# Will this change to a Trainium2 kernel pass its check?

The kernel runs 3 model parts in a row (persimmon, moonl, qwen317) on the 8 cores of one Trainium2 chip. It is written with Tile and Bass and kept as a source tree under src/, which a build step joins into one file. The check builds it, runs it in the instruction-level simulator with the race detector on, and compares the outputs with a reference. The source before the change passes.

## The change

~~~diff
--- a/src/common/consts.py
+++ b/src/common/consts.py
@@ -22,10 +22,12 @@
         for name, n in vectors:
             small(ctx, self.raw[:, self.at[name] : self.at[name] + n], ctx.ins[name].rearrange("(p k) -> p k", p=P), queue)
         return lambda: ctx.nc.vector.tensor_copy(self.vec[:, first : first + count], self.raw[:, first : first + count])
+    def log_and_exp(self, ctx):
+        ctx.nc.scalar.preload_act_table_set("natural_log_exp_and_others")
     def first(self, ctx):
         nc = ctx.nc
         self.widen_first = self._load(ctx, FIRST, "gpsimd")
-        nc.scalar.preload_act_table_set("natural_log_exp_and_others")
+        self.log_and_exp(ctx)
         nc.gpsimd.memset(self.ident[:], 1.0)
         nc.gpsimd.affine_select(self.ident[:], self.ident[:], pattern=[[-1, P]], compare_op=ALU.is_equal,
                                 fill=0.0, base=0, channel_multiplier=1)
--- a/src/common/places.py
+++ b/src/common/places.py
@@ -43,7 +43,7 @@
     "m_part": (3, A + 55, A + 58), "m_arrived": (3, A, A + 3, A + 6, A + 16, A + 19), "m_y1": (3, W + 116),
 }
 QWEN = {
-    "k_past": (4, W + 106.5, W + 110.5, W + 84, A + 10), "v_past": (16, W),
+    "k_past": (4, A + 10, W + 106.5, W + 84, W + 110.5), "v_past": (16, W),
     "q_kT": (8, W + 16, A + 24), "q_w_qkv": (16, W + 60), "q_w_o": (8, W + 76),
     "q_sums": (1 / 32, A + 61), "q_sq": (1, A + 22.5), "q_n": (4, W + 119), "q_hT_own": (0.5, W + 123), "q_hT": (4, W + 24),
     "q_h": (4, W + 31), "q_part": (1, W + 35), "q_arrived": (8, W + 36), "q_y2": (1, W + 44), "q_one": (0.125, W + 45),
--- a/src/common/types.py
+++ b/src/common/types.py
@@ -4,6 +4,7 @@
 ACT = mybir.ActivationFunctionType
 ALU = mybir.AluOpType
 AX = mybir.AxisListType
+ENGINES = {mybir.EngineType.PE, mybir.EngineType.Activation, mybir.EngineType.DVE}
 CORES = 8
 GROUP = [list(range(CORES))]
 P = 128
--- a/src/moonl/down.py
+++ b/src/moonl/down.py
@@ -1,7 +1,7 @@
 from src.common.arena import Banks
 from src.common.exchange import Exchange
 from src.common.pipeline import Pipeline
-from src.common.types import ALU, BF, F32, OWN, P
+from src.common.types import ALU, BF, ENGINES, F32, OWN, P
 from src.moonl import config as c
 ORDER = (4, 0, 1, 2, 3)
 def tile(ctx, plan, i, pipe, ring):
@@ -29,19 +29,23 @@
         ctx.nc.vector.tensor_tensor(plan.y[lo:hi, a : a + 512], y[lo:hi, :], plan.x3[lo:hi, a : a + 512], ALU.add)
         if done:
             done(a // 512)
-def run(ctx, plan, done, take):
+def run(ctx, plan, squares, normed, send):
     plan.arrived = {i: ctx.tile("m_arrived", [P, c.WIDTH], BF) for i in ORDER}
     plan.y = ctx.tile("m_y1", [c.MY_TOKENS, c.WIDTH], BF)
     pipe, ring, sums = Pipeline(ctx, "m_down"), Banks(ctx, "m_down", range(6)), Banks(ctx, "m_sum", [6, 7])
-    def send(ex, i, part):
+    def scatter(ex, i, part):
         ex.scatter(plan.arrived[i][:], part[:], "R (S j) f -> S (R j) f", j=OWN)
-    with Exchange(ctx, [plan.arrived[ORDER[0]][:]], "m_first") as ex:
-        send(ex, ORDER[0], tile(ctx, plan, ORDER[0], pipe, ring))
-    parts = [tile(ctx, plan, i, pipe, ring) for i in ORDER[1:3]]
-    collect(ctx, plan, ORDER[:1], sums, done)
-    take()
-    with Exchange(ctx, [plan.arrived[i][:] for i in ORDER[1:]], "m_down") as ex:
-        for n, i in enumerate(ORDER[1:]):
-            send(ex, i, parts[n] if n < 2 else tile(ctx, plan, i, pipe, ring))
-    collect(ctx, plan, ORDER[1:], sums)
+    first, *rest = ORDER
+    with ctx.tc.manual_schedule(engines=ENGINES):
+        with Exchange(ctx, [plan.arrived[first][:]], "m_first") as ex:
+            scatter(ex, first, tile(ctx, plan, first, pipe, ring))
+        parts = [tile(ctx, plan, rest[0], pipe, ring)]
+        collect(ctx, plan, [first], sums, squares)
+        normed()
+        parts.append(tile(ctx, plan, rest[1], pipe, ring))
+        send()
+        with Exchange(ctx, [plan.arrived[i][:] for i in rest], "m_down") as ex:
+            for n, i in enumerate(rest):
+                scatter(ex, i, parts[n] if n < 2 else tile(ctx, plan, i, pipe, ring))
+    collect(ctx, plan, rest, sums)
 
--- a/src/persimmon/down.py
+++ b/src/persimmon/down.py
@@ -1,8 +1,7 @@
-from concourse import mybir
 from src.common.arena import Banks
 from src.common.exchange import Exchange
 from src.common.pipeline import Pipeline
-from src.common.types import ALU, BF, CORES, F32, OWN, P
+from src.common.types import ALU, BF, CORES, ENGINES, F32, OWN, P
 from src.persimmon import config as c
 CHUNKS = c.WIDTH // 512
 HALVES = ((0, 1, 2, 3), (4, 5))
@@ -33,7 +32,7 @@
         if a >= 0:
             collect(ctx, plan, a, sums)
             done(a)
-    with Exchange(ctx, [t[:] for t in plan.arrived], "down") as ex, ctx.tc.manual_schedule(engines={mybir.EngineType.PE}):
+    with Exchange(ctx, [t[:] for t in plan.arrived], "down") as ex, ctx.tc.manual_schedule(engines=ENGINES):
         for a in range(CHUNKS):
             part = ctx.tile("part", [P, c.TILES, 512], BF)
             section(ctx, plan, a, HALVES[0], part, pipe, ring)
--- a/src/qwen317/take.py
+++ b/src/qwen317/take.py
@@ -8,15 +8,17 @@
         plan.sums = ctx.tile("q_sums", [P, 8], F32)
     sq = ctx.tile("q_sq", [P, 512], BF)
     ctx.nc.scalar.activation(sq[OWN, :], y1[OWN, 512 * a : 512 * a + 512], ACT.Square, accum_out=plan.sums[OWN, a : a + 1])
-def send(ctx, plan, y1):
+def normed(ctx, plan, y1):
     nc, s = ctx.nc, plan.sums
     nc.vector.scalar_tensor_tensor(s[OWN, 3:4], s[OWN, 0:1], 2.0, s[OWN, 1:2], ALU.mult, ALU.add)
     nc.vector.tensor_tensor(s[OWN, 4:5], s[OWN, 3:4], s[OWN, 2:3], ALU.add)
     norms.inverse_root(ctx, s[OWN, 5:6], s[OWN, 4:5], c.EPS, 1.0 / c.WIDTH, OWN)
-    n = ctx.tile("q_n", [P, c.WIDTH], BF)
+    n = plan.n = ctx.tile("q_n", [P, c.WIDTH], BF)
     nc.vector.tensor_scalar_mul(n[OWN, : c.BEFORE], y1[OWN, :], s[OWN, 5:6])
     nc.vector.tensor_copy(n[OWN, c.BEFORE :], n[OWN, : c.WIDTH - c.BEFORE])
-    spread, ps = n[OWN, :].rearrange("t (p k) -> t k p", k=c.KT), Banks(ctx, "q_hT", [7]).next([P, c.KT, c.BATCH], BF)
+def send(ctx, plan):
+    nc = ctx.nc
+    spread, ps = plan.n[OWN, :].rearrange("t (p k) -> t k p", k=c.KT), Banks(ctx, "q_hT", [7]).next([P, c.KT, c.BATCH], BF)
     for k in range(c.KT):
         nc.tensor.transpose(ps[:, k, :], spread[:, k, :], ctx.const.ident[OWN, OWN])
     own, plan.hT = ctx.tile("q_hT_own", [P, c.KT * c.BATCH], BF), ctx.tile("q_hT", [P, CORES, c.KT * c.BATCH], BF)
--- a/src/schedule.py
+++ b/src/schedule.py
@@ -73,7 +73,7 @@
     m_oproj.run(ctx, plan)
     ctx.stage()
     ring = Banks(ctx, "kT", [2, 3])
-    for quarter in range(4):
+    for quarter in (0, 1):
         q_loads.turn_keys(ctx, after, quarter, keys[quarter], ring)
     q_loads.gain(ctx, after, plan.hg_arrived)
     ctx.stream.hold(plan.hg_arrived)
@@ -81,7 +81,11 @@
     m_up.run(ctx, plan)
     exchange.publish(ctx, 0, plan.y0[:], p.TILES, plan.hg_arrived)
     ctx.stage()
-    m_down.run(ctx, plan, lambda a: take.squares(ctx, after, plan.y, a), lambda: take.send(ctx, after, plan.y))
+    ctx.const.log_and_exp(ctx)
+    m_down.run(ctx, plan, lambda a: take.squares(ctx, after, plan.y, a), lambda: take.normed(ctx, after, plan.y),
+               lambda: take.send(ctx, after))
+    for quarter in (2, 3):
+        q_loads.turn_keys(ctx, after, quarter, keys[quarter], ring)
 def qwen(ctx, before, plan):
     out.begin(ctx, plan, before.y)
     take.copies(ctx, plan)
~~~

## Review

The change moves key turning for quarters 2 and 3 after m_down, reorders k_past places, and widens manual_schedule to three engines. The question here: in which order does src/schedule.py run the stages, and where are the key tiles made?

~~~text
$ cat -n src/schedule.py | sed -n '1,80p'
1	from src.common import exchange
2	from src.common.arena import Banks
3	from src.moonl import attention as m_attention
4	from src.moonl import config as m
5	from src.moonl import down as m_down
6	from src.moonl import latent
7	from src.moonl import loads as m_loads
8	from src.moonl import oproj as m_oproj
9	from src.moonl import query
10	from src.moonl import up as m_up
11	from src.moonl.plan import Plan as Moonl
12	from src.persimmon import attention, down, heads, ln1, ln2, loads, oproj, up
13	from src.persimmon import config as p
14	from src.persimmon.plan import Plan as Persimmon
15	from src.qwen317 import attention as q_attention
16	from src.qwen317 import heads as q_heads
17	from src.qwen317 import loads as q_loads
18	from src.qwen317 import out, take
19	from src.qwen317.plan import Plan as Qwen
20	def persimmon(ctx, plan, after):
21	    loads.x(ctx, plan, (0,))
22	    loads.qkv(ctx, plan)
23	    own = loads.own_rows(ctx, plan)
24	    ctx.stream.hold(own)
25	    loads.x(ctx, plan, (1, 2, 3, 4, 5))
26	    ctx.const.first(ctx)
27	    loads.biases(ctx, plan)
28	    heads.load_tables(ctx, plan, own)
29	    ctx.const.rest(ctx)
30	    attention.run(ctx, plan, oproj.begin(ctx, plan))
31	    loads.up(ctx, plan)
32	    loads.down(ctx, plan)
33	    ctx.stage()
34	    ctx.const.blocks(ctx)
35	    oproj.run(ctx, plan)
36	    ln2.run(ctx, plan)
37	    ctx.stream.hold(plan.hg_arrived)
38	    m_loads.q(ctx, after)
39	    up.run(ctx, plan)
40	    m_loads.lift(ctx, after)
41	    ctx.stage()
42	    m_loads.tables(ctx, after)
43	    q_loads.masks(ctx, later := Qwen())
44	    q_loads.tables(ctx, later)
45	    finish = down.run(ctx, plan, lambda a: moonl_begins(ctx, plan, after, a), lambda a: load_ahead(ctx, plan, after, a))
46	    ctx.stage()
47	    return finish, later
48	def load_ahead(ctx, before, plan, a):
49	    if a:
50	        ctx.stream.hold(before.sent[a])
51	        m_loads.o(ctx, plan, a - 1)
52	    if a == 1:
53	        m_loads.turn_lift(ctx, plan)
54	def moonl_begins(ctx, before, plan, a):
55	    plan.y0 = before.y
56	    if a < latent.CHUNKS:
57	        latent.squares(ctx, plan, a)
58	    if a == latent.CHUNKS - 1:
59	        latent.norm(ctx, plan)
60	def moonl(ctx, plan, after, finish_before):
61	    latent.turn_own(ctx, plan)
62	    latent.project(ctx, plan)
63	    query.run(ctx, plan)
64	    finish_before()
65	    ctx.stream.hold(plan.lat_arrived)
66	    keys = [q_loads.keys(ctx, quarter) for quarter in range(4)]
67	    m_loads.mlp(ctx, plan)
68	    q_loads.weights(ctx, after)
69	    latent.turn_all(ctx, plan)
70	    m_attention.run(ctx, plan)
71	    m_attention.lift(ctx, plan)
72	    ctx.stage()
73	    m_oproj.run(ctx, plan)
74	    ctx.stage()
75	    ring = Banks(ctx, "kT", [2, 3])
76	    for quarter in range(4):
77	        q_loads.turn_keys(ctx, after, quarter, keys[quarter], ring)
78	    q_loads.gain(ctx, after, plan.hg_arrived)
79	    ctx.stream.hold(plan.hg_arrived)
80	    q_loads.values(ctx, after)
~~~

The last lines showed the order: four key quarters loaded at line 66, turned at lines 76 and 77 with banks 2 and 3. The question here: what tiles do keys and turn_keys make, and who writes them?

~~~text
$ cat -n src/qwen317/loads.py | sed -n '1,80p'
1	import concourse.bass as bass
2	from src.common import evac, order
3	from src.common.arena import Banks
4	from src.common.stream import small
5	from src.common.types import ALU, BF, F32, OWN, P
6	from src.qwen317 import config as c
7	def weights(ctx, plan):
8	    plan.w_qkv = ctx.tile("q_w_qkv", [P, c.KT, 512], BF)
9	    plan.w_o = ctx.tile("q_w_o", [P, c.HEADS_A_KEY, c.WIDTH], BF)
10	    ctx.stream.load(plan.w_qkv, *((plan.w_qkv[:, :, lo:hi], ctx.ins[f"qwen317_w_{name}"].rearrange("(p k) c -> p k c", p=P))
11	                                  for name, lo, hi in (("q", 0, 256), ("k", 256, 384), ("v", 384, 512))))
12	    ctx.stream.rows(plan.w_o, ctx.ins["qwen317_w_o"], order="(k p) c -> p k c")
13	def cache(ctx, name):
14	    return ctx.ins[f"qwen317_{name}_past"].rearrange("b h (p s) e -> p b (h s) e", s=c.ST)
15	def values(ctx, plan):
16	    plan.v_past = ctx.tile("v_past", [P, c.BATCH, c.ST, c.HEAD], BF)
17	    ctx.stream.load(plan.v_past, *((plan.v_past[:, b : b + 8], cache(ctx, "v")[:, b : b + 8]) for b in (0, 8)))
18	def keys(ctx, quarter):
19	    k_past = ctx.tile("k_past", [P, 4, c.ST, c.HEAD], BF)
20	    ctx.stream.load(k_past, (k_past[:], cache(ctx, "k")[:, 4 * quarter : 4 * quarter + 4]))
21	    return k_past
22	def turn_keys(ctx, plan, quarter, k_past, ring):
23	    if quarter == 0:
24	        plan.kT = [ctx.tile("q_kT", [P, 8, c.PAST], BF) for _ in range(2)]
25	    for b in range(0, 4, 2):
26	        ps = ring.next([P, 2, c.PAST], BF)
27	        for a in range(2):
28	            for s in range(c.ST):
29	                ctx.nc.tensor.transpose(ps[:, a, 128 * s : 128 * s + 128], k_past[:, b + a, s, :], ctx.const.ident[:])
30	        at = 4 * (quarter % 2) + b
31	        evac.copy(ctx, plan.kT[quarter // 2][:, at : at + 2, :], ps[:])
32	def masks(ctx, plan):
33	    g = ctx.nc.gpsimd
34	    plan.of_batch, plan.source = ctx.tile("of_batch", [P, c.BATCH, c.PAIR], BF), ctx.tile("source", [P, c.PAIR], BF)
35	    plan.own_row, plan.head = ctx.tile("own_row", [P, c.PAIR], BF), ctx.tile("head", [P, 2], F32)
36	    def where(tile, pattern, base, row, op=ALU.is_equal, fill=0.0):
37	        g.affine_select(tile, tile, pattern=pattern, compare_op=op, fill=fill, base=base, channel_multiplier=row)
38	    g.memset(plan.of_batch[:], 1.0)
39	    for d in range(c.HEADS_A_KEY):
40	        where(plan.of_batch[:, :, 16 * d : 16 * d + 16], [[1, 16], [-1, 16]], 0, 0)
41	    g.memset(plan.source[:], 0.0)
42	    pid, rows = ctx.nc.sync.partition_id(), slice(OWN * c.SOURCE, OWN * c.SOURCE + OWN)
43	    small(ctx, plan.source[64:80, :OWN], ctx.const.ident[rows, bass.ds(pid * OWN, OWN)], "sync")
44	    g.memset(plan.own_row[:], 0.0)
45	    by_four = plan.own_row[:].rearrange("p (d e f) -> p d e f", d=2, f=4)
46	    for n in range(c.GROUPS):
47	        where(by_four[:, :, :, n], [[-16, 2], [-4, 4]], -33 * n, 1, ALU.not_equal, 1.0)
48	    g.memset(plan.head[:], 0.0)
49	    for n in range(c.ROWS // 16):
50	        block = ctx.tile("head_block", [P, 1], F32)
51	        g.memset(block[:], 1.0)
52	        where(block[:], [[0, 1]], -16 * n, 1, ALU.is_ge)
53	        where(block[:], [[0, 1]], 16 * n + 15, -1, ALU.is_ge)
54	        g.tensor_tensor(plan.head[:, n % 2 : n % 2 + 1], plan.head[:, n % 2 : n % 2 + 1], block[:], ALU.add)
55	def tables(ctx, plan):
56	    nc = ctx.nc
57	    plan.table = ctx.tile("q_table", [c.ROWS, 2, 2, c.HEAD], F32)
58	    raw = ctx.tile("q_raw", [c.ROWS, 4, c.HEAD], BF)
59	    for n, name in enumerate(("cos", "sin")):
60	        for half in range(2):
61	            small(ctx, raw[:, n, 64 * half : 64 * half + 64], ctx.ins[f"qwen317_{name}"].broadcast_to([c.ROWS, 64]), "gpsimd")
62	    for n, name in enumerate(("g_qn", "g_kn")):
63	        small(ctx, raw[:, 2 + n, :], ctx.ins[f"qwen317_{name}"].unsqueeze(0).broadcast_to([c.ROWS, c.HEAD]), "gpsimd")
64	    for n, factor in enumerate((c.SCALE, 1.0)):
65	        nc.vector.scalar_tensor_tensor(plan.table[:, n, 0, :], raw[:, 0, :], factor, raw[:, 2 + n, :], ALU.mult, ALU.mult)
66	        for half in range(2):
67	            lo, other = 64 * half, 64 - 64 * half
68	            nc.vector.scalar_tensor_tensor(plan.table[:, n, 1, lo : lo + 64], raw[:, 1, lo : lo + 64], factor * (2 * half - 1),
69	                                           raw[:, 2 + n, other : other + 64], ALU.mult, ALU.mult)
70	def gain(ctx, plan, behind):
71	    for k in range(c.KT):
72	        mul = ctx.nc.vector.tensor_scalar_mul(plan.w_qkv[:, k, :], plan.w_qkv[:, k, :], ctx.const.col("qwen317_g_a", k))
73	        order.after(ctx, mul, behind, "DVE takes the norm before ahead of this")
~~~

The question here: at which places do k_past, the key tiles and the m_ tiles lie?

~~~text
$ cat -n src/common/places.py | sed -n '1,80p'
1	SBUF_KB = 207.5
2	W, A = 16.5, 145.0
3	def _const(byte, size):
4	    return (size / 1024, byte / 1024)
5	CONST = {
6	    "ident": _const(0, 256), "mask": _const(256, 256), "ones": _const(512, 256), "pick": _const(768, 32),
7	    "vec": _const(800, 480), "eps": (32 / 1024, 1280 / 1024, 1312 / 1024), "own16": _const(1344, 32), "own": _const(1376, 192),
8	    "source": _const(9248, 64), "vec_rows": _const(1632, 256), "vec_raw": _const(1888, 256), "pick_i": _const(2848, 1152),
9	    "stats": (160 / 1024, *((2144 + 160 * i) / 1024 for i in range(4))),
10	    "rows": _const(4000, 4096),
11	    "x_own": _const(8096, 4096),
12	    "q_raw": _const(8096, 1024), "own_row": _const(9120, 64), "head": _const(9184, 32), "head_block": _const(9216, 32),
13	    "table": _const(12192, 3072), "swing": _const(15264, 1536),
14	    "m_turn_k": _const(12192, 512), "m_turn_q": _const(12704, 512), "m_cs": _const(13216, 256),
15	    "q_table": _const(13472, 2048), "of_batch": _const(15520, 1024),
16	}
17	PERSIMMON = {
18	    "w_qkv_in": (24, W + 24), "w_qkv": (24, W),
19	    "w_o": (16, *(W + 24 + 16 * a for a in range(4))),
20	    "w_up": (16, *(W + 88.5 + 16 * m for m in range(2))),
21	    "w_down": (8, W, W + 8, W + 16, W + 120.5),
22	    "h": (24, A), "b_qkv": (1.5, A + 59.5), "bias": (1.5, W + 124.5), "moments": (1 / 32, A + 56.5), "first_moments": (1 / 32, A + 56.625), "all_moments": (1 / 16, A + 56.75), "b_col": (1, A + 57),
23	    "x": (4, *(W + 88.5 + 4 * i for i in range(6))), "n1": (4, *(W + 112.5 + 4 * i for i in range(3))),
24	    "qT": (6, A + 24), "kT": (3, A + 30), "v": (3, A + 33), "sq": (2, A + 36), "qn": (2, A + 38, A + 40), "turned": (1, A + 42, A + 43),
25	    "tmp": (2, A + 44), "p": (1.5, A + 47, A + 48.5, A + 50), "pT": (1.5, A + 51.5, A + 53, A + 54.5),
26	    "one": (1 / 32, *(A + 56 + i / 32 for i in range(16))), "mix_out": (3, A + 56.5), "mix_in": (3, A + 59.5),
27	    "cs": (0.5, A + 46), "gains": (0.5, A + 46.5),
28	    "x1": (8, A + 24), "n2": (4, A + 32), "h2": (3, A + 36), "h2_all": (9, A, A + 3, A + 9, A + 15),
29	    "hid": (12, A + 39), "relu": (1.5, A + 51, A + 52.5, A + 54), "y0": (4, A + 51),
30	    "part": (6, A + 56, A + 32), "arrived": (6, *(A + 6 * a for a in range(4))),
31	}
32	MOONL = {
33	    "m_w_q": (54, W + 24), "m_w_kv": (10.5, W + 78),
34	    "m_w_lift": (18, W + 88.5), "m_w_kT": (9, W + 106.5),
35	    "m_w_o": (12, W, W + 12, A + 39),
36	    "m_w_gu": (24, W + 24), "m_w_down": (12, W + 48),
37	    "m_n1": (3, W + 115.5), "m_h": (2, W + 118.5), "m_lat_own": (1, W + 120.5), "m_lat": (5, A), "m_latT": (5, A + 5),
38	    "m_qT": (2, A + 10), "m_rot": (1.5, A + 12), "m_t1": (3, A + 13.5), "m_t2": (3, W + 121.5), "m_rotT": (1, W + 124.5),
39	    "m_qL": (5.75, A + 32), "m_p": (1.25, A + 56, A + 57.25, A + 58.5), "m_pT": (2, A + 18, A + 20), "m_mixL": (5.75, A + 24),
40	    "m_mixT": (2, A + 30), "m_one": (1 / 32, *(A + 55 + i / 32 for i in range(16))), "m_sq": (1, A + 38),
41	    "m_x3": (6, A + 32), "m_n3": (3, A + 39), "m_h3": (2, A + 42), "m_h3_all": (7.5, W + 88.5, W + 91, W + 96),
42	    "m_hid": (5, A + 44), "m_th": (1.25, A + 10, A + 11.25), "m_gate": (1.25, A + 12.5, A + 13.75),
43	    "m_part": (3, A + 55, A + 58), "m_arrived": (3, A, A + 3, A + 6, A + 16, A + 19), "m_y1": (3, W + 116),
44	}
45	QWEN = {
46	    "k_past": (4, W + 106.5, W + 110.5, W + 84, A + 10), "v_past": (16, W),
47	    "q_kT": (8, W + 16, A + 24), "q_w_qkv": (16, W + 60), "q_w_o": (8, W + 76),
48	    "q_sums": (1 / 32, A + 61), "q_sq": (1, A + 22.5), "q_n": (4, W + 119), "q_hT_own": (0.5, W + 123), "q_hT": (4, W + 24),
49	    "q_h": (4, W + 31), "q_part": (1, W + 35), "q_arrived": (8, W + 36), "q_y2": (1, W + 44), "q_one": (0.125, W + 45),
50	    "q_qk": (1, W + 45.125), "q_u": (1, W + 46.125), "q_t": (1, W + 47.125), "q_sq2": (1, W + 48.125), "q_qkv": (0.75, W + 49.125),
51	    "q_qm": (1, W + 50), "q_p": (1, W + 51), "q_pT": (1, W + 52), "q_dot": (0.5, W + 53), "q_fresh": (0.0625, W + 53.5),
52	    "q_mix": (0.125, W + 53.625),
53	}
54	PLACES = CONST | PERSIMMON | MOONL | QWEN
~~~

turn_keys reads k_past on the tensor engine and evac.copy writes q_kT; places puts k_past at four addresses, with A+10 also under m_qT, m_rot, m_t1, m_th and m_gate. The places lines gave offsets but not the order in which k_past quarters take them. The question here: how does src/common/arena.py choose a place and a bank?

~~~text
$ cat -n src/common/arena.py | sed -n '1,80p'
1	from contextlib import ExitStack
2	from src.common.places import PLACES, SBUF_KB
3	KB = 1024
4	BANK = 2 * KB
5	SIZE = {"bfloat16": 2, "float32": 4}
6	class Arena:
7	    def __init__(self, tc):
8	        self.stack, self.count, self.turns = ExitStack(), 0, {}
9	        self.sb = self.stack.enter_context(tc.sbuf_pool(name="arena", bufs=1))
10	        self.ps = self.stack.enter_context(tc.psum_pool(name="banks", bufs=1))
11	    def _tag(self, name):
12	        self.count += 1
13	        return f"{name}_{self.count}"
14	    def tile(self, name, shape, dtype):
15	        size, *slots = PLACES[name]
16	        turn = self.turns[name] = self.turns.get(name, -1) + 1
17	        offset, need = int(slots[turn % len(slots)] * KB), SIZE[dtype.name]
18	        for n in shape[1:]:
19	            need *= n
20	        assert need <= size * KB and offset + need <= SBUF_KB * KB and offset % 32 == 0, (name, need, size, offset)
21	        return self.sb.tile(shape, dtype, name=name, tag=self._tag(name), offset=offset)
22	    def bank(self, name, shape, dtype, bank):
23	        return self.ps.tile(shape, dtype, name=name, tag=self._tag(name), offset=bank * BANK)
24	    def close(self):
25	        self.stack.close()
26	class Banks:
27	    def __init__(self, ctx, name, banks):
28	        self.mem, self.name, self.banks, self.turn = ctx.mem, name, list(banks), 0
29	    def next(self, shape, dtype):
30	        bank = self.banks[self.turn % len(self.banks)]
31	        self.turn += 1
32	        return self.mem.bank(self.name, shape, dtype, bank)
~~~

Arena takes slots in turn, so quarter 0 moves to A+10, quarter 1 to W+106.5 and quarter 3 to W+110.5, while quarter 2 stays at W+84. The diff shows only parts of the moonl down loop. The question here: what do tile and collect in src/moonl/down.py issue?

~~~text
$ cat -n src/moonl/down.py | sed -n '1,60p'
1	from src.common.arena import Banks
2	from src.common.exchange import Exchange
3	from src.common.pipeline import Pipeline
4	from src.common.types import ALU, BF, F32, OWN, P
5	from src.moonl import config as c
6	ORDER = (4, 0, 1, 2, 3)
7	def tile(ctx, plan, i, pipe, ring):
8	    nc, part, banks = ctx.nc, ctx.tile("m_part", [P, c.WIDTH], BF), [ring.next([P, 512], F32) for _ in range(c.WIDTH // 512)]
9	    with pipe.section() as s:
10	        for a, y in enumerate(banks):
11	            cols = slice(512 * a, 512 * a + 512)
12	            for k in range(c.HT):
13	                last = nc.tensor.matmul(y[:], plan.hid[:, k, i].rearrange("p r j -> p (r j)"), plan.w_down[:, k, cols],
14	                                        start=k == 0, stop=k == c.HT - 1)
15	            engine = ("act", "dve")[(a + i) % 2]
16	            s.wait(engine, "full", s.add("full", last))
17	            s.add(engine, nc.scalar.mul(part[:, cols], y[:], 0.5) if engine == "act" else nc.vector.tensor_scalar_mul(part[:, cols], y[:], 0.5))
18	        s.finish([plan.hid, plan.w_down], "full")
19	        s.finish([part, *banks], "act", "dve")
20	    return part
21	def collect(ctx, plan, tiles, ring, done=None):
22	    n = c.MY_TOKENS
23	    lo, hi = OWN * min(tiles), OWN * (max(tiles) + 1)
24	    for a in range(0, c.WIDTH, 512):
25	        y = ring.next([n, 512], F32)
26	        for t, i in enumerate(tiles):
27	            ctx.nc.tensor.matmul(y[:], ctx.const.pick_i[:, i, :n], plan.arrived[i][:, a : a + 512], start=t == 0,
28	                                 stop=t == len(tiles) - 1)
29	        ctx.nc.vector.tensor_tensor(plan.y[lo:hi, a : a + 512], y[lo:hi, :], plan.x3[lo:hi, a : a + 512], ALU.add)
30	        if done:
31	            done(a // 512)
32	def run(ctx, plan, done, take):
33	    plan.arrived = {i: ctx.tile("m_arrived", [P, c.WIDTH], BF) for i in ORDER}
34	    plan.y = ctx.tile("m_y1", [c.MY_TOKENS, c.WIDTH], BF)
35	    pipe, ring, sums = Pipeline(ctx, "m_down"), Banks(ctx, "m_down", range(6)), Banks(ctx, "m_sum", [6, 7])
36	    def send(ex, i, part):
37	        ex.scatter(plan.arrived[i][:], part[:], "R (S j) f -> S (R j) f", j=OWN)
38	    with Exchange(ctx, [plan.arrived[ORDER[0]][:]], "m_first") as ex:
39	        send(ex, ORDER[0], tile(ctx, plan, ORDER[0], pipe, ring))
40	    parts = [tile(ctx, plan, i, pipe, ring) for i in ORDER[1:3]]
41	    collect(ctx, plan, ORDER[:1], sums, done)
42	    take()
43	    with Exchange(ctx, [plan.arrived[i][:] for i in ORDER[1:]], "m_down") as ex:
44	        for n, i in enumerate(ORDER[1:]):
45	            send(ex, i, parts[n] if n < 2 else tile(ctx, plan, i, pipe, ring))
46	    collect(ctx, plan, ORDER[1:], sums)
~~~

The moonl tile lines showed ACT and DVE multiplies by 0.5 inside pipeline sections; collect adds on DVE outside them. The diff widens the manual schedule of persimmon down from PE to three engines. The question here: what stands inside that block?

~~~text
$ cat -n src/persimmon/down.py | sed -n '1,60p'
1	from concourse import mybir
2	from src.common.arena import Banks
3	from src.common.exchange import Exchange
4	from src.common.pipeline import Pipeline
5	from src.common.types import ALU, BF, CORES, F32, OWN, P
6	from src.persimmon import config as c
7	CHUNKS = c.WIDTH // 512
8	HALVES = ((0, 1, 2, 3), (4, 5))
9	def section(ctx, plan, a, tiles, part, pipe, ring):
10	    nc, banks = ctx.nc, [ring.next([P, 512], F32) for _ in tiles]
11	    with pipe.section() as s:
12	        for i, y in zip(tiles, banks):
13	            for k in range(c.HT):
14	                last = nc.tensor.matmul(y[:], plan.hid[:, k, i].rearrange("p r j -> p (r j)"), plan.w_down[a][:, k, :],
15	                                        start=k == 0, stop=k == c.HT - 1)
16	            engine, copy = (("act", nc.scalar.copy), ("dve", nc.vector.tensor_copy))[i % 2]
17	            s.wait(engine, "full", s.add("full", last))
18	            s.add(engine, copy(part[:, i, :], y[:]))
19	        s.finish([plan.hid, plan.w_down[a]], "full")
20	        s.finish([part, *banks], "act", "dve")
21	def collect(ctx, plan, a, ring):
22	    nc, n, cols = ctx.nc, c.MY_TOKENS, slice(512 * a, 512 * a + 512)
23	    y = ring.next([n, 512], F32)
24	    nc.tensor.matmul(y[:], ctx.const.ones[64:65, :n], plan.rows[64:65, cols], start=True, stop=False)
25	    for i in range(c.TILES):
26	        nc.tensor.matmul(y[:], ctx.const.pick_i[:, i, :], plan.arrived[a][:, i, :], start=False, stop=i == c.TILES - 1)
27	    nc.vector.tensor_tensor(plan.y[:, cols], y[:], plan.x1[:, cols], ALU.add)
28	def run(ctx, plan, done, after):
29	    plan.sent, plan.arrived = [], [ctx.tile("arrived", [P, c.TILES, 512], BF) for _ in range(CHUNKS)]
30	    plan.y = ctx.tile("y0", [c.MY_TOKENS, c.WIDTH], BF)
31	    pipe, ring, sums = Pipeline(ctx, "down"), Banks(ctx, "down", range(6)), Banks(ctx, "sum", [6])
32	    def finish(a):
33	        if a >= 0:
34	            collect(ctx, plan, a, sums)
35	            done(a)
36	    with Exchange(ctx, [t[:] for t in plan.arrived], "down") as ex, ctx.tc.manual_schedule(engines={mybir.EngineType.PE}):
37	        for a in range(CHUNKS):
38	            part = ctx.tile("part", [P, c.TILES, 512], BF)
39	            section(ctx, plan, a, HALVES[0], part, pipe, ring)
40	            finish(a - 1)
41	            section(ctx, plan, a, HALVES[1], part, pipe, ring)
42	            plan.sent.append(ex.scatter(plan.arrived[a][:], part[:], "R (S j) i f -> S (R j) i f", j=OWN))
43	            after(a)
44	    return lambda: finish(CHUNKS - 1)
~~~

The persimmon block holds sections, collect, done and after, whose PE, ACT and DVE instructions the wider engine set would pin. Hazards: engine order in that block, late readers of W+84, W+110.5 and A+24, banks 2 and 3 late. The question here: what do squares and send in src/qwen317/take.py touch?

~~~text
$ cat -n src/qwen317/take.py | sed -n '1,30p'
1	from src.common import exchange, norms
2	from src.common.arena import Banks
3	from src.common.types import ACT, ALU, BF, CORES, F32, P
4	from src.qwen317 import config as c
5	OWN = slice(64, 80)
6	def squares(ctx, plan, y1, a):
7	    if a == 0:
8	        plan.sums = ctx.tile("q_sums", [P, 8], F32)
9	    sq = ctx.tile("q_sq", [P, 512], BF)
10	    ctx.nc.scalar.activation(sq[OWN, :], y1[OWN, 512 * a : 512 * a + 512], ACT.Square, accum_out=plan.sums[OWN, a : a + 1])
11	def send(ctx, plan, y1):
12	    nc, s = ctx.nc, plan.sums
13	    nc.vector.scalar_tensor_tensor(s[OWN, 3:4], s[OWN, 0:1], 2.0, s[OWN, 1:2], ALU.mult, ALU.add)
14	    nc.vector.tensor_tensor(s[OWN, 4:5], s[OWN, 3:4], s[OWN, 2:3], ALU.add)
15	    norms.inverse_root(ctx, s[OWN, 5:6], s[OWN, 4:5], c.EPS, 1.0 / c.WIDTH, OWN)
16	    n = ctx.tile("q_n", [P, c.WIDTH], BF)
17	    nc.vector.tensor_scalar_mul(n[OWN, : c.BEFORE], y1[OWN, :], s[OWN, 5:6])
18	    nc.vector.tensor_copy(n[OWN, c.BEFORE :], n[OWN, : c.WIDTH - c.BEFORE])
19	    spread, ps = n[OWN, :].rearrange("t (p k) -> t k p", k=c.KT), Banks(ctx, "q_hT", [7]).next([P, c.KT, c.BATCH], BF)
20	    for k in range(c.KT):
21	        nc.tensor.transpose(ps[:, k, :], spread[:, k, :], ctx.const.ident[OWN, OWN])
22	    own, plan.hT = ctx.tile("q_hT_own", [P, c.KT * c.BATCH], BF), ctx.tile("q_hT", [P, CORES, c.KT * c.BATCH], BF)
23	    nc.vector.tensor_copy(own[:], ps[:].rearrange("p k b -> p (k b)"))
24	    plan.arrived = exchange.gather(ctx, "take", plan.hT[:], own[:])
25	def copies(ctx, plan):
26	    plan.h = ctx.tile("q_h", [P, c.KT, c.ROWS], BF)
27	    got = plan.hT[:, c.SOURCE, :].rearrange("p (k b) -> p k b", b=c.BATCH)
28	    for lo, engine in ((0, ctx.nc.vector.tensor_copy), (8, ctx.nc.scalar.copy)):
29	        out = plan.h[:, lo : lo + 8, :].rearrange("p k (r b) -> p k r b", b=c.BATCH)
30	        engine(out, got[:, lo : lo + 8, :].unsqueeze(2).broadcast_to([P, 8, c.ROWS // c.BATCH, c.BATCH]))
~~~

The question here: what follows m_down.run in src/schedule.py, which could meet the late key turning?

~~~text
$ cat -n src/schedule.py | sed -n '72,97p'
72	    ctx.stage()
73	    m_oproj.run(ctx, plan)
74	    ctx.stage()
75	    ring = Banks(ctx, "kT", [2, 3])
76	    for quarter in range(4):
77	        q_loads.turn_keys(ctx, after, quarter, keys[quarter], ring)
78	    q_loads.gain(ctx, after, plan.hg_arrived)
79	    ctx.stream.hold(plan.hg_arrived)
80	    q_loads.values(ctx, after)
81	    m_up.run(ctx, plan)
82	    exchange.publish(ctx, 0, plan.y0[:], p.TILES, plan.hg_arrived)
83	    ctx.stage()
84	    m_down.run(ctx, plan, lambda a: take.squares(ctx, after, plan.y, a), lambda: take.send(ctx, after, plan.y))
85	def qwen(ctx, before, plan):
86	    out.begin(ctx, plan, before.y)
87	    take.copies(ctx, plan)
88	    ps = q_heads.project(ctx, plan)
89	    q_heads.norm_and_turn(ctx, plan, ps)
90	    exchange.publish(ctx, 1, before.y[:], m.TILES, plan.arrived)
91	    q_attention.run(ctx, plan)
92	    out.run(ctx, plan)
93	def run(ctx):
94	    first, second = Persimmon(), Moonl()
95	    finish, third = persimmon(ctx, first, second)
96	    moonl(ctx, second, third, finish)
97	    qwen(ctx, second, third)
~~~

qwen starts with out.begin, take.copies and heads, and would now follow the late key turning. The question here: does evac.copy name ACT and DVE?

~~~text
$ cat -n src/common/evac.py | sed -n '1,19p'
1	from src.common.types import ACT, ALU
2	def copy(ctx, out, in_, scale=None, on=None):
3	    nc = ctx.nc
4	    act = ctx.turn() if on is None else on == "act"
5	    if act:
6	        if scale is None:
7	            nc.scalar.copy(out, in_)
8	        else:
9	            nc.scalar.mul(out, in_, scale)
10	    elif scale is None:
11	        nc.vector.tensor_copy(out, in_)
12	    else:
13	        nc.vector.tensor_scalar_mul(out, in_, scale)
14	def affine(ctx, out, in_, scale, bias, on=None):
15	    act = ctx.turn() if on is None else on == "act"
16	    if act:
17	        ctx.nc.scalar.activation(out, in_, ACT.Identity, bias=bias, scale=scale)
18	    else:
19	        ctx.nc.vector.tensor_scalar(out, in_, scale, bias, ALU.mult, ALU.add)
~~~

evac names scalar or vector. The new first slot A+10 lies on m_qT, m_rot and m_t1. The question here: in src/moonl/query.py, which instructions read m_qT, m_rot and m_t1 last, and do they stand before the keys loads?

~~~text
$ cat -n src/moonl/query.py | sed -n '1,45p'
1	from src.common import evac, rotary
2	from src.common.arena import Banks
3	from src.common.types import BF, F32, P
4	from src.moonl import config as c
5	def plain(ctx, plan):
6	    nc, n = ctx.nc, c.MY_TOKENS
7	    plan.qT, ring = ctx.tile("m_qT", [P, c.HEADS, n], BF), Banks(ctx, "m_q", [4, 5])
8	    for lo in (0, 6):
9	        ps = ring.next([P, 6, n], F32)
10	        for h in range(6):
11	            for k in range(c.KT):
12	                nc.tensor.matmul(ps[:, h, :], plan.w_q[:, k, lo + h, : c.NOPE], plan.h[:, k, :], start=k == 0, stop=k == c.KT - 1)
13	        evac.copy(ctx, plan.qT[:, lo : lo + 6, :], ps[:])
14	def rotated(ctx, plan):
15	    nc, n = ctx.nc, c.MY_TOKENS
16	    rot, ring = ctx.tile("m_rot", [n, c.HEADS, c.ROT], BF), Banks(ctx, "m_rot", [1, 2])
17	    for lo, hi in ((0, 8), (8, 12)):
18	        ps = ring.next([n, hi - lo, c.ROT], F32)
19	        for k in range(c.KT):
20	            nc.tensor.matmul(ps[:], plan.h[:, k, :], plan.w_q[:, k, lo:hi, c.NOPE :], start=k == 0, stop=k == c.KT - 1)
21	        rotary.turn(ctx, [rot[:, lo:hi, :]], ps[:], plan.turn_q, plan.t1[:, lo:hi, :], plan.t2[:, lo:hi, :])
22	    return rot
23	def turn_rotated(ctx, plan, rot):
24	    n = c.MY_TOKENS
25	    plan.rotT = ctx.tile("m_rotT", [P, c.TILES, c.PAIRS, 16], BF)
26	    ps = Banks(ctx, "m_rotT", [3]).next([P, c.PAIRS, n], BF)
27	    for a in range(c.PAIRS):
28	        ctx.nc.tensor.transpose(ps[:, a, :], rot[:, 2 * a : 2 * a + 2, :].rearrange("p h e -> p (h e)"), ctx.const.ident[:n, :n])
29	    evac.copy(ctx, plan.rotT[:].rearrange("p i a j -> p a i j"), ps[:].rearrange("p a (i j) -> p a i j", j=16))
30	def lift(ctx, plan):
31	    nc, n = ctx.nc, c.MY_TOKENS
32	    plan.qL, ring = ctx.tile("m_qL", [P, c.LT, c.TILES, 2, c.PAIRS, 16], BF), Banks(ctx, "m_qL", [0, 1, 2, 4, 5])
33	    for k in range(c.LT):
34	        for par in range(2):
35	            ps = ring.next([P, c.PAIRS, n], F32)
36	            for a in range(c.PAIRS):
37	                h = 2 * a + par
38	                nc.tensor.matmul(ps[:, a, :], plan.w_kT[:, h, 128 * k : 128 * k + 128], plan.qT[:, h, :], start=True, stop=True)
39	            ps4 = ps[:].rearrange("p a (i j) -> p a i j", j=16)
40	            evac.copy(ctx, plan.qL[:, k, :, par].rearrange("p i a j -> p a i j"), ps4, c.SCALE)
41	def run(ctx, plan):
42	    rot = rotated(ctx, plan)
43	    plain(ctx, plan)
44	    turn_rotated(ctx, plan, rot)
45	    lift(ctx, plan)
~~~

query.py reads m_qT, m_rot and m_t1 before the key loads are written. The bank pairs 2 and 3 of the kT ring now serve behind m_down. The question here: which banks does each Banks or bank use in src take?

~~~text
$ grep -rnE 'Banks\(|\.bank\(' src
src/qwen317/attention.py:7:    ps = Banks(ctx, "q_qT", [5]).next([P, c.ROWS], BF)
src/qwen317/attention.py:11:    s = Banks(ctx, "q_s", [6]).next([c.ROWS, c.PAST], F32)
src/qwen317/attention.py:33:    ps, pT = Banks(ctx, "q_pT", [7]).next([P, c.ST, c.ROWS], BF), ctx.tile("q_pT", [P, c.ST, c.ROWS], BF)
src/qwen317/attention.py:37:    out = Banks(ctx, "q_mix", [5]).next([P, 2, c.BATCH], F32)
src/qwen317/take.py:19:    spread, ps = n[OWN, :].rearrange("t (p k) -> t k p", k=c.KT), Banks(ctx, "q_hT", [7]).next([P, c.KT, c.BATCH], BF)
src/qwen317/heads.py:6:    ps = Banks(ctx, "q_qkv", [4]).next([c.ROWS, 4, c.HEAD], F32)
src/qwen317/out.py:7:    plan.part_ps, plan.parts = Banks(ctx, "q_o", [3]).next([P, 512], F32), ctx.tile("q_arrived", [P, CORES, 512], BF)
src/qwen317/out.py:21:    y = Banks(ctx, "q_y2", [0]).next([P, 512], F32)
src/moonl/latent.py:22:    turn.with_gain(ctx, Banks(ctx, "m_turn", [6, 7]), plan.n1, lambda k: plan.h[:, k, :], "moonl_g_a")
src/moonl/latent.py:25:    ps = Banks(ctx, "m_kv", [0]).next([n, c.LAT + c.ROT], F32)
src/moonl/latent.py:39:    plan.latT, ring = ctx.tile("m_latT", [P, c.LT + 1, c.TOKENS], BF), Banks(ctx, "m_latT", [6, 7])
src/moonl/down.py:35:    pipe, ring, sums = Pipeline(ctx, "m_down"), Banks(ctx, "m_down", range(6)), Banks(ctx, "m_sum", [6, 7])
src/moonl/query.py:7:    plan.qT, ring = ctx.tile("m_qT", [P, c.HEADS, n], BF), Banks(ctx, "m_q", [4, 5])
src/moonl/query.py:16:    rot, ring = ctx.tile("m_rot", [n, c.HEADS, c.ROT], BF), Banks(ctx, "m_rot", [1, 2])
src/moonl/query.py:26:    ps = Banks(ctx, "m_rotT", [3]).next([P, c.PAIRS, n], BF)
src/moonl/query.py:32:    plan.qL, ring = ctx.tile("m_qL", [P, c.LT, c.TILES, 2, c.PAIRS, 16], BF), Banks(ctx, "m_qL", [0, 1, 2, 4, 5])
src/moonl/up.py:9:    ring = Banks(ctx, "m_gu", range(2, 2 + RING))
src/moonl/attention.py:33:    one_bank, two_banks = Banks(ctx, "m_s", [0, 1, 2, 3]), Banks(ctx, "m_s2", [0, 2])
src/moonl/attention.py:34:    ps_t, ps_m, waiting, pTs = Banks(ctx, "m_pT", [4, 5]), Banks(ctx, "m_mix", [6, 7]), [], {}
src/moonl/attention.py:65:    plan.mixT, ring = ctx.tile("m_mixT", [P, c.HEADS, n], BF), Banks(ctx, "m_lift", [0, 2])
src/moonl/loads.py:41:    plan.w_kT, ring = ctx.tile("m_w_kT", [P, c.HEADS, c.LAT], BF), Banks(ctx, "m_kT", [7, 6])
src/moonl/oproj.py:10:    ring = Banks(ctx, "m_x3", [4, 5, 6])
src/moonl/oproj.py:36:    turn.with_gain(ctx, Banks(ctx, "m_turn3", [0, 1]), rows, lambda k: own[:, k * n : k * n + n], "moonl_g_m", step=2)
src/schedule.py:75:    ring = Banks(ctx, "kT", [2, 3])
src/common/arena.py:32:        return self.mem.bank(self.name, shape, dtype, bank)
src/common/consts.py:55:        turned = ctx.mem.bank("vecT", [P, count], BF, 7)
src/persimmon/down.py:31:    pipe, ring, sums = Pipeline(ctx, "down"), Banks(ctx, "down", range(6)), Banks(ctx, "sum", [6])
src/persimmon/ln2.py:27:    own, ring = ctx.tile("h2", [P, c.KT * n], BF), Banks(ctx, "turn2", [6, 7])
src/persimmon/up.py:10:    ring = Banks(ctx, "up", range(RING))
src/persimmon/attention.py:32:    ps_qk, ps_v, ps_t, ps_m = (Banks(ctx, name, [bank]) for name, bank in (("qk", 0), ("v", 1), ("turn", 6), ("mix", 7)))
src/persimmon/attention.py:33:    one_bank, two_banks, ps_ln = Banks(ctx, "s", [2, 3, 4]), Banks(ctx, "s2", [2, 4]), Banks(ctx, "ln1", [5])
src/persimmon/attention.py:34:    early, waiting, turned_p, turned, normed = Banks(ctx, "ln1", [2, 3, 4, 5]), [], [], {}, {}
src/persimmon/attention.py:58:        qkv.bias_rows(ctx, plan, Banks(ctx, "bias", [6, 7]))
src/persimmon/oproj.py:7:    ring, plan.x1_ps = Banks(ctx, "x1_ps", [0, 1, 2, 3]), []
~~~

The bank lists show kT on 2 and 3, m_down on 0 to 5 and q_o on 3. Out.begin takes bank 3, also in the kT ring. The question here: how long is part_ps held, and what writes it first?

~~~text
$ cat -n src/qwen317/out.py | sed -n '1,27p'
1	from src.common import exchange
2	from src.common.arena import Banks
3	from src.common.types import BF, CORES, F32, P
4	from src.qwen317 import config as c
5	from src.qwen317.take import OWN
6	def begin(ctx, plan, y1):
7	    plan.part_ps, plan.parts = Banks(ctx, "q_o", [3]).next([P, 512], F32), ctx.tile("q_arrived", [P, CORES, 512], BF)
8	    ctx.nc.gpsimd.memset(plan.parts[:], 0.0)
9	    for a in range(4):
10	        lo = 512 * a % c.BEFORE
11	        ctx.nc.tensor.matmul(plan.part_ps[32 * a : 32 * a + 32, :], plan.source[OWN, :], y1[OWN, lo : lo + 512], start=True, stop=False)
12	def run(ctx, plan):
13	    nc, ps = ctx.nc, plan.part_ps
14	    for d in range(2):
15	        for a in range(4):
16	            nc.tensor.matmul(ps[32 * a : 32 * a + 32, :], plan.mix[:, 16 * d : 16 * d + 32], plan.w_o[:, d, 512 * a : 512 * a + 512],
17	                             start=False, stop=d == 1)
18	    part = ctx.tile("q_part", [P, 512], BF)
19	    nc.scalar.copy(part[:], ps[:])
20	    exchange.to_rank0(ctx, "out", lambda r: plan.parts[:, r, :], part[:], plan.parts[:])
21	    y = Banks(ctx, "q_y2", [0]).next([P, 512], F32)
22	    for r in range(CORES):
23	        nc.tensor.matmul(y[:], ctx.const.ident[:], plan.parts[:, r, :], start=r == 0, stop=r == CORES - 1)
24	    y2 = ctx.tile("q_y2", [P, 512], BF)
25	    nc.vector.tensor_copy(y2[:], y[:])
26	    for a in range(4):
27	        (nc.sync, nc.scalar)[a % 2].dma_start(out=ctx.outs[2][:, 512 * a : 512 * a + 512], in_=y2[32 * a : 32 * a + 16, :])
~~~

Out.begin writes bank 3 first and part_ps is held until line 19, past attention, so a kT turn left behind it would block. Whether slots are granted in program order or as instructions are scheduled stays open. It decides who takes bank 3 first: the kT turns or part_ps, whose matmuls need rows 64 to 79 of y1. The question here: does the changed kernel pass the check?

## Verdict

1. The change turns key quarters 2 and 3 after m_down, reorders the k_past slots, orders PE, ACT and DVE in both down regions, splits take.send and adds a table preload.
2. Bytes: quarters 2 and 3 now stay longer at W+84 to W+88 and W+110.5 to W+114.5. In places.py m_h3_all spans W+88.5 to W+103.5, q_w_o ends at W+84, m_y1 starts at W+116. Quarter 0 at A+10 is turned before m_up. q_kT[1] at A+24 to A+32 meets no later tile.
3. Quarter 0's load waits for m_qT, m_rot and m_t1, which query.py reads without data from loads behind it. The old fourth load had that wait too.
4. Engine order: evac.py names ACT or DVE. In moonl, the tile for rest[1] reuses A+55 after the first scatter; squares, normed and the transposes precede the tile for rest[2]. No listed engine waits for its own later instruction.
5. Heaviest risk: out.begin holds bank 3 until out.run, and attention needs the kT turns on banks 2 and 3. If begin took bank 3 first, the build would deadlock. Its matmuls need rows 64 to 79 of y1, which the first collect writes; the turns are written earlier and have their inputs early, so they likely go first. Slot order was not confirmed, so this is open.
6. The effects of the preload and of a collective inside a manual region were not read to the end either; both likely hold.

Forecast: passes.

## The check

~~~text
tile_stack_persimmon_moonl_qwen317.py: 43 modules, 1531 lines
Relative error of output 0 in the simulator: 3.826e-03
Relative error of output 1 in the simulator: 5.262e-03
Relative error of output 2 in the simulator: 5.652e-03
1 passed
~~~

## What the pass rests on

The result showed that the changed kernel passes; the errors are at most 5.652e-03. The reordered k_past slots keep the late quarters 2 and 3 off A+10. The question here: does src/moonl/up.py write m_th and m_gate, which places.py puts on A+10 to A+15, in m_up itself?

~~~text
$ cat -n src/moonl/up.py | sed -n '1,49p'
1	from src.common.arena import Banks
2	from src.common.pipeline import Pipeline
3	from src.common.types import ACT, ALU, BF, CORES, F32, OWN, P
4	from src.moonl import config as c
5	RING, SLOTS = 6, 2
6	def run(ctx, plan):
7	    nc, n = ctx.nc, c.MY_TOKENS
8	    plan.hid = ctx.tile("m_hid", [P, c.HT, c.TILES, CORES, OWN], BF)
9	    ring = Banks(ctx, "m_gu", range(2, 2 + RING))
10	    banks = [ring.next([P, 4, n], F32) for _ in range(RING)]
11	    ths, gates = ([ctx.tile(name, [P, 4, n], F32) for _ in range(SLOTS)] for name in ("m_th", "m_gate"))
12	    with Pipeline(ctx, "m_up", ("full", "act", "mid", "dve")).section() as s:
13	        begun = 0
14	        for m in range(c.HT):
15	            ys = {}
16	            for half in range(2):
17	                for part in range(2):
18	                    s.wait("tensor", "dve", (begun - RING) // 2 + 1)
19	                    ys[half, part] = banks[begun % RING]
20	                    begun += 1
21	            step = 1 if m == 0 else len(plan.hg)
22	            for first in range(0, len(plan.hg), step):
23	                for (half, part), y in ys.items():
24	                    for lo, hi, h in plan.hg[first : first + step]:
25	                        h4 = h[:].rearrange("p r (k t) -> p r k t", t=n)
26	                        for k in range(lo, hi):
27	                            last = nc.tensor.matmul(y[:], plan.w_gu[:, part, k, 128 * m : 128 * m + 128],
28	                                                    h4[:, 4 * half : 4 * half + 4, k - lo, :], start=k == 0, stop=k == c.KT - 1)
29	                    if hi == c.KT:
30	                        full = s.add("full", last)
31	                        _finish(ctx, plan, s, m, half, part, y, full, ths, gates)
32	        s.finish([plan.w_gu, *(h for _, _, h in plan.hg)], "full")
33	        s.finish([plan.hid, *banks, *ths, *gates], "dve")
34	def _finish(ctx, plan, s, m, half, part, y, full, ths, gates):
35	    nc, pair = ctx.nc, s.count["dve"]
36	    th, gate = ths[pair % SLOTS], gates[pair % SLOTS]
37	    if part == 0:
38	        s.wait("act", "full", full)
39	        s.wait("act", "dve", pair - SLOTS + 1)
40	        s.wait("dve", "act", s.add("act", nc.scalar.activation(th[:], y[:], ACT.Tanh, scale=0.5)))
41	        s.add("mid", nc.vector.scalar_tensor_tensor(gate[:], th[:], 1.0, y[:], ALU.add, ALU.mult))
42	        return
43	    out = plan.hid[:, m, :, 4 * half : 4 * half + 4, :].rearrange("p i r j -> p r i j")
44	    g4, u4 = (t.rearrange("p r (i j) -> p r i j", j=OWN) for t in (gate[:], y[:]))
45	    s.wait("dve", "full", full)
46	    s.wait("dve", "mid", s.count["mid"])
47	    for a in range(4):
48	        last = nc.vector.tensor_tensor(out[:, a], g4[:, a], u4[:, a], ALU.mult)
49	    s.add("dve", last)
~~~

The last lines showed that src/moonl/up.py writes th at line 40 and gate at line 41, inside the m_up section; both are placed in A+10 to A+15. The question here: does the build still find an order when quarter 3, now turned behind m_down, gets A+10 back?

The k_past order in src/common/places.py guards the bytes A+10 to A+14. It gives them to quarter 0, turned before m_up. With the old order quarter 3 lies there, and its transposes now stand behind m_down and so behind the no_sync_barrier of ctx.stage(). The section of m_up must write m_th and m_gate on those bytes first. The section waits for the release of k_past, and the release waits for code behind the barrier. Tile's scheduler should stop the build with a deadlock on a tile slot.

~~~diff
--- a/src/common/places.py
+++ b/src/common/places.py
@@ -43,7 +43,7 @@
     "m_part": (3, A + 55, A + 58), "m_arrived": (3, A, A + 3, A + 6, A + 16, A + 19), "m_y1": (3, W + 116),
 }
 QWEN = {
-    "k_past": (4, A + 10, W + 106.5, W + 84, W + 110.5), "v_past": (16, W),
+    "k_past": (4, W + 106.5, W + 110.5, W + 84, A + 10), "v_past": (16, W),
     "q_kT": (8, W + 16, A + 24), "q_w_qkv": (16, W + 60), "q_w_o": (8, W + 76),
     "q_sums": (1 / 32, A + 61), "q_sq": (1, A + 22.5), "q_n": (4, W + 119), "q_hT_own": (0.5, W + 123), "q_hT": (4, W + 24),
     "q_h": (4, W + 31), "q_part": (1, W + 35), "q_arrived": (8, W + 36), "q_y2": (1, W + 44), "q_one": (0.125, W + 45),
~~~

The build should stop with "Deadlock detected!": the m_up section likely waits for the bytes of the fourth k_past tile, whose last transposes stand behind the stage barrier. No simulator run should take place.

~~~text
tile_stack_persimmon_moonl_qwen317.py: 43 modules, 1531 lines
E   concourse.bass_interp.DeadlockException: Deadlock detected!
E   Tile m_gate_3356 (needed by I-4956, InstRemoteWaitInc from src/common/pipeline.py:15) is waiting for a slot of tag 'm_gate_492' of pool 'arena' (bufs=1); live tiles on the bytes of that tag's free slots: k_past_2813.
E   Tile m_th_3355 (needed by I-4955, InstRemoteWaitInc from src/common/pipeline.py:15) is waiting for a slot of tag 'm_th_491' of pool 'arena' (bufs=1); live tiles on the bytes of that tag's free slots: k_past_2813.
E   Tile m_th_3354 (needed by I-4954, InstRemoteWaitInc from src/common/pipeline.py:15) is waiting for a slot of tag 'm_th_490' of pool 'arena' (bufs=1); live tiles on the bytes of that tag's free slots: k_past_2813.
E   Tile m_gate_3357 (needed by I-4957, InstRemoteWaitInc from src/common/pipeline.py:15) is waiting for a slot of tag 'm_gate_493' of pool 'arena' (bufs=1); live tiles on the bytes of that tag's free slots: k_past_2813.
E   If tiles on the same bytes must be live at the same time, give one of them other bytes, for example with offset= or a larger ring window.
Core 0 deadlocked waiting for tile slot m_gate_3356 (space=SB, bytes=163840, tag=Some("m_gate_492_arena_95")) in I-4956
Core 0 deadlocked waiting for tile slot m_th_3355 (space=SB, bytes=163840, tag=Some("m_th_491_arena_95")) in I-4955
Core 0 deadlocked waiting for tile slot m_th_3354 (space=SB, bytes=163840, tag=Some("m_th_490_arena_95")) in I-4954
Core 0 deadlocked waiting for tile slot m_gate_3357 (space=SB, bytes=163840, tag=Some("m_gate_493_arena_95")) in I-4957
(cores stuck: [0]; every core's waits and its program are in check.log)
1 failed
~~~

## Why

In src/common/places.py the changed k_past entry gives quarter 0 the bytes from A+10, where m_th and m_gate also lie. The changed src/schedule.py turns quarter 0 before m_up and quarters 2 and 3 behind m_down. With the old slot order restored on the changed kernel, quarter 3 lay at A+10, and the build stopped: four m_th and m_gate tiles waited for slots whose bytes k_past_2813 held. The runs do not isolate the stage barrier, the wider engine sets, the table preload, or the sharing of bank 3 by the kT ring and part_ps. In these kernels, the build held where the k_past quarter on the bytes of m_th and m_gate was turned before m_up, and failed where it was turned behind m_down.

Read before the verdict: src/schedule.py:1-80, src/qwen317/loads.py:1-80, src/common/places.py:1-80, src/common/arena.py:1-80, src/moonl/down.py:1-60, src/persimmon/down.py:1-60, src/qwen317/take.py:1-30, src/schedule.py:72-97, src/common/evac.py:1-19, src/moonl/query.py:1-45, src/qwen317/out.py:1-27.
